# Will this change to a Trainium2 kernel pass its check?

The kernel runs 3 model parts in a row (gptneo, yuan, nllbd) on the 8 cores of one Trainium2 chip. It is written with Tile and Bass and kept as a source tree under src/, which a build step joins into one file. The check builds it, runs it in the instruction-level simulator with the race detector on, and compares the outputs with a reference. The source before the change passes.

## The change

~~~diff
--- a/src/common/consts.py
+++ b/src/common/consts.py
@@ -9,7 +9,7 @@
         self.mask = place("mask", [P, P], BF16, 768)
         self.ones = place("ones", [P, P], BF16, 1024)
         nc.vector.memset(self.ones[:], 1.0)
-        self.block = place("block", [P, 4], FP32, 2080)
+        self.block = place("block", [P, 8], FP32, 2080)
         self.minus_half = place("minus_half", [P, 1], FP32, 2048)
         self.spare = place("spare", [P, 1], FP32, 3136)
         nc.vector.memset(self.minus_half[:], -0.5)
@@ -20,5 +20,5 @@
         nc = env.nc
         nc.gpsimd.memset(self.mask[:], 0.0)
         nc.gpsimd.affine_select(out=self.mask[:], in_=self.mask[:], compare_op=ALU.is_ge, fill=MASKED, base=0, pattern=[[-1, P]], channel_multiplier=1)
-        nc.vector.tensor_reduce(out=self.block[:], in_=self.eye32[:].rearrange("p (c s) -> p c s", c=4), axis=AX.X, op=ALU.add)
+        nc.vector.tensor_reduce(out=self.block[:], in_=self.eye32[:].rearrange("p (c s) -> p c s", c=8), axis=AX.X, op=ALU.add)
 
--- a/src/gptneo/hand.py
+++ b/src/gptneo/hand.py
@@ -43,7 +43,7 @@
         turned = env.arena.bank(f"neo_out{h}", 6 + h, [P, CORES, P], BF16)
         for r in range(CORES):
             nc.tensor.transpose(turned[:, r, :], stream_block(gath, r, h), env.consts.eye[:])
-        evac.copy(nc, "act" if h else "dve", whole[:, h, :, :], turned[:])
+        evac.copy(nc, "act", whole[:, h, :, :], turned[:])
     return whole
 def store(env, whole):
     return env.nc.sync.dma_start(out=env.outs[0][:, :], in_=whole[:].rearrange("p h r n -> p (h r n)"))
--- a/src/schedule.py
+++ b/src/schedule.py
@@ -20,7 +20,7 @@
 from src.yuan import keys, rope, scores, soft, values
 from src.yuan import project as yuan_project
 from src.yuan import weights as yuan_weights
-from src.yuan.config import HEADS, KEY_PIECES, PIECES, STAGES
+from src.yuan.config import HEADS, KEY_PIECES, OCTS, PIECES, STAGES
 from src.yuan.plan import PLAN as YUAN
 ALL = {ENGINE.SP, ENGINE.PE, ENGINE.Activation, ENGINE.DVE, ENGINE.Pool}
 def run(tc, ins, outs):
@@ -58,7 +58,7 @@
     trig = rope.angles(env, yuan, second)
     output_bias = weights.residual_biases(env, nllbd, second)
     yuan_project.fold_gain(env, second, qkv, 0, 16)
-    env.warm.spin(84)
+    env.warm.spin(50)
     small = yuan("small")
     by_head, turned = [], 0
     def turn(n):
@@ -71,7 +71,7 @@
             turned += 1
             if len(stages) < KEY_PIECES:
                 stages.append(yuan_weights.load_keys(env, yuan, len(stages)))
-    own, gath = neo_hand.settle(env, neo, got, second, parts)
+    own, gath = own_gath = neo_hand.settle(env, neo, got, second, parts)
     turn(9)
     banks = yuan_project.banks(env)
     rstd = yuan_project.scale(env, gath, small)
@@ -93,16 +93,14 @@
     weights.load(env, nllbd, tiles, "w_a", "wo")
     own_scores = soft.own_scores(env, yuan, q, k, small)
     p, diag = soft.weights(env, yuan, scores.by_sequence(env, yuan, raw), own_scores, small)
-    pz = soft.turn(env, yuan, p)
+    spread, pz = soft.turn(env, p), yuan("pz")
+    soft.spread(env, pz, spread, 0, OCTS // 4)
+    soft.spread(env, pz, spread, OCTS // 4, OCTS)
     mix = values.bank(env)
     for g in range(PIECES):
         values.piece(env, mix, vals[g], pz, g)
         if g == 0:
             values.new_position(env, mix, v_new, diag)
-        if g == PIECES // 2:
-            whole = neo_hand.output(env, neo, gath)
-        if g >= PIECES - 4:
-            env.warm.spin(2)
     mixT = values.finish(env, yuan, mix)
     part = yuan_hand.project(env, yuan, mixT, wo, 0)
     got = yuan_hand.scatter(env, yuan, part, 0)
@@ -114,7 +112,8 @@
     yuan_hand.settle(env, got, own, mine, 0)
     gath = yuan_gath = yuan_hand.announce(env, yuan, got, own, mine)
     center.subtract(env, mid, mean)
-    env.warm.spin(18)
+    whole = neo_hand.output(env, neo, own_gath[1])
+    env.warm.spin(6)
     raw = attend.banks(env, "a", P)
     attend.masks(env, raw, env.consts.mask[:])
     out = project.product(env, gath, mid, "a", (0, 1, 4))
@@ -135,11 +134,12 @@
     memT = nllbd("memT")
     for i in range(SB):
         memory.turn(env, nllbd, tiles, i, memT)
+    kcT = memory.keys(env, nllbd, tiles, memT, second.col("nllbd_b_ck"))
     mid = center.gains(env, nllbd, second, tiles, "c")
     x, gath = hand.settle(env, nllbd, got, base, "a")
     mean, bias = fold("c", mid)
     center.subtract(env, mid, mean)
-    kcT = memory.keys(env, nllbd, tiles, memT, second.col("nllbd_b_ck"))
+    vc = memory.values(env, nllbd, tiles, memT)
     out = project.product(env, gath, mid, "c", (0,))
     small, arrived = project.scale(env, nllbd, gath, "c")
     base = hand.base(env, nllbd, x[:], output_bias["c"], "c")
@@ -150,7 +150,7 @@
     raw = attend.banks(env, "c", SB * P)
     attend.scores(env, raw, qT, kcT)
     p = attend.soft(env, nllbd, raw, small, "c")
-    vc = memory.values(env, nllbd, tiles, memT)
+    env.warm.spin(6)
     mixT = attend.mixed(env, nllbd, p, [vc[:, i, :] for i in range(SB)], second.col("nllbd_b_cv"), "c")
     part = hand.project(env, nllbd, "c", lambda n: [(mixT[:], tiles["wco"][:, n * 512 : (n + 1) * 512])])
     got = hand.scatter(env, nllbd, part, "c")
--- a/src/yuan/config.py
+++ b/src/yuan/config.py
@@ -20,11 +20,12 @@
 KEY_PIECES = HEADS * PAST // POSITIONS
 STAGES = 8
 PASSING, SHORT = 7, 1024
-RUN = 4
-BLOCKS = 4
+RUN = 8
+SEQUENCES = 4
+BLOCKS = SEQUENCES * HEADS
 ROWS = P // BLOCKS
-QUADS = P * HEADS // BLOCKS
-PIECE = 4
-PIECES = QUADS // PIECE
+OCTS = P // SEQUENCES
+PIECE = 2
+PIECES = OCTS // PIECE
 QKV_PIECE = 4
 
--- a/src/yuan/plan.py
+++ b/src/yuan/plan.py
@@ -1,6 +1,6 @@
 from src.common.arena import KB
 from src.common.kinds import BF16, CORES, FP32, P
-from src.yuan.config import BLOCKS, E, HE, HEADS, KD, KEY_PIECES, PAST, PIECE, PIECES, POSITIONS, QKV_PIECE, QUADS, RUN, STAGES
+from src.yuan.config import BLOCKS, E, HE, HEADS, KD, KEY_PIECES, PAST, PIECE, PIECES, POSITIONS, QKV_PIECE, OCTS, RUN, STAGES
 PLAN = {
     "cos": ([P, 64], FP32, "const", 2368),
     "sin": ([P, 64], FP32, "const", 2624),
@@ -13,7 +13,7 @@
     "qT": ([P, P, HEADS], BF16, "act", 5 * KB + 512),
     "scores": ([P, HEADS, P], FP32, "act", 6 * KB),
     "p": ([P, HEADS, PAST], BF16, "act", 7 * KB),
-    "pz": ([P, QUADS, RUN, BLOCKS], BF16, "act", 8 * KB + 512),
+    "pz": ([P, OCTS, RUN, BLOCKS], BF16, "act", 20 * KB),
     "diag": ([P, HEADS, P], BF16, "act", 10 * KB + 512),
     "mixT": ([P, HEADS, P], BF16, "act", 11 * KB),
     "small": ([P, 32], FP32, "act", 11 * KB + 512),
--- a/src/yuan/soft.py
+++ b/src/yuan/soft.py
@@ -1,6 +1,6 @@
 from src.common.kinds import ACT, ALU, AX, BF16, P
 from src.common.softmax import exponentials, normalise, row_shift
-from src.yuan.config import BLOCKS, HEADS, QUADS, ROWS, RUN, SCALE
+from src.yuan.config import HEADS, ROWS, RUN, SCALE, SEQUENCES
 def own_scores(env, place, q, k, small):
     mine, scratch = small[:, 2:4], place("scratch")
     for h in range(HEADS):
@@ -26,18 +26,20 @@
     for h in range(HEADS):
         nc.gpsimd.tensor_scalar(out=diag[:, h, :], in0=env.consts.eye32[:], scalar1=mine[:, h : h + 1], scalar2=None, op0=ALU.mult)
     return p, diag
-def turn(env, place, p):
-    pz = place("pz")
+def turn(env, p):
     turned = env.arena.bank("yuan_p_turned", 4, [P, RUN, P], BF16)
     runs = p[:].rearrange("b h (s j) -> b j (h s)", j=RUN)
-    for j in range(RUN):
-        for u in range(2):
-            env.nc.tensor.transpose(turned[u * P // 2 : (u + 1) * P // 2, j, :], runs[:, j, :], env.consts.eye[:])
-    rows = turned[:].rearrange("p j (q u) -> p q j u", u=2)
-    for u in range(2):
-        wide = rows[:, :, :, u].unsqueeze(3).to_broadcast([P, QUADS, RUN, HEADS])
-        mine = env.consts.block[:, u * HEADS : (u + 1) * HEADS].unsqueeze(1).unsqueeze(1).to_broadcast([P, QUADS, RUN, HEADS])
-        env.nc.vector.tensor_tensor(out=pz[:, :, :, u * HEADS : (u + 1) * HEADS], in0=wide, in1=mine, op=ALU.mult)
-    assert BLOCKS * ROWS == P
-    return pz
+    rows = HEADS * ROWS
+    for u in range(SEQUENCES):
+        for j in range(RUN):
+            env.nc.tensor.transpose(turned[u * rows : (u + 1) * rows, j, :], runs[:, j, :], env.consts.eye[:])
+    return turned
+def spread(env, pz, turned, first, last):
+    n = last - first
+    rows = turned[:].rearrange("p j (q u) -> p q j u", u=SEQUENCES)
+    for u in range(SEQUENCES):
+        cut = slice(u * HEADS, (u + 1) * HEADS)
+        wide = rows[:, first:last, :, u].unsqueeze(3).to_broadcast([P, n, RUN, HEADS])
+        mine = env.consts.block[:, cut].unsqueeze(1).unsqueeze(1).to_broadcast([P, n, RUN, HEADS])
+        env.nc.vector.tensor_tensor(out=pz[:, first:last, :, cut], in0=wide, in1=mine, op=ALU.mult)
 
--- a/src/yuan/values.py
+++ b/src/yuan/values.py
@@ -6,11 +6,11 @@
 def piece(env, mix, vals, pz, g):
     out = mix[:].rearrange("p b h -> p (b h)")
     for q in range(PIECE):
-        quad = g * PIECE + q
+        at = g * PIECE + q
         for j in range(RUN):
             first = g == 0 and q == 0 and j == 0
             last = g == PIECES - 1 and q == PIECE - 1 and j == RUN - 1
-            env.nc.tensor.matmul(out[:, quad * BLOCKS : (quad + 1) * BLOCKS], lhsT=vals[:, q, j, :], rhs=pz[:, quad, j, :], start=first, stop=last, skip_group_check=True)
+            env.nc.tensor.matmul(out[:, at * BLOCKS : (at + 1) * BLOCKS], lhsT=vals[:, q, j, :], rhs=pz[:, at, j, :], start=first, stop=last, skip_group_check=True)
 def new_position(env, mix, v_new, diag):
     for h in range(HEADS):
         env.nc.tensor.matmul(mix[:, :, h], lhsT=v_new[:, h, :], rhs=diag[:, h, :], start=False, stop=False, skip_group_check=True)
--- a/src/yuan/weights.py
+++ b/src/yuan/weights.py
@@ -1,5 +1,5 @@
 from src.common.kinds import P
-from src.yuan.config import HEADS, KD, PAST, PASSING, PIECE, POSITIONS, QKV_PIECE, RUN, SHORT
+from src.yuan.config import HEADS, KD, PAST, PASSING, PIECE, POSITIONS, QKV_PIECE, RUN, SEQUENCES, SHORT
 def load_qkv(env, place):
     chunks = []
     for i in range(KD // QKV_PIECE):
@@ -20,7 +20,8 @@
     return env.stream.load(tile, (tile[:], src), run=SHORT if g < PASSING else None)
 def load_values(env, place, g):
     tile = place(f"vals{g}")
-    src = env.ins["yuan_v_past"][g * PIECE * 2 : (g + 1) * PIECE * 2]
-    src = src.rearrange("(q u) h (s j) e -> (u h s) q (j e)", u=2, j=RUN)
+    n = PIECE * SEQUENCES
+    src = env.ins["yuan_v_past"][g * n : (g + 1) * n]
+    src = src.rearrange("(q u) h (s j) e -> (u h s) q (j e)", u=SEQUENCES, j=RUN)
     return env.stream.load(tile, (tile[:].rearrange("p q j e -> p q (j e)"), src))
 
~~~

## Review

The change enlarges the block tile, moves pz to another offset of the act region, splits soft.turn, and moves neo_hand.output, memory.keys and memory.values in src/schedule.py. In which order does src/schedule.py issue these steps?

~~~text
$ cat -n src/schedule.py | sed -n '26,105p'
26	def run(tc, ins, outs):
27	    with tc.sbuf_pool(name="arena", bufs=1) as sbuf, tc.psum_pool(name="banks", bufs=1) as psum:
28	        env = Env(tc, ins, outs, Arena(sbuf, psum))
29	        env.stream, env.exchange = Stream(env), Exchange(env)
30	        with tc.manual_schedule(engines=ALL):
31	            layers(env)
32	def layers(env):
33	    nc = env.nc
34	    neo, yuan, nllbd = (Placer(env.arena, name, plan) for name, plan in (("neo", NEO), ("yuan", YUAN), ("nllbd", NLLBD)))
35	    x = neo("x")
36	    env.stream.load(x, (x[:], env.ins["gptneo_x"][:, :]))
37	    first, second = Table(env, "first", 0, 5), Table(env, "second", 1024, 5)
38	    first.add("gptneo_g_m", "gptneo_b_m", "gptneo_b_up")
39	    second.add("gptneo_b_down", "yuan_g_a", "yuan_cos", "yuan_sin")
40	    for block in COLUMNS:
41	        second.add(f"nllbd_g_{block}", f"nllbd_b_{block}", *(f"nllbd_{b}" for b in BIASES[block]))
42	    second.add("nllbd_b_ck", "nllbd_b_cv", "nllbd_b_o", "nllbd_b_co", "nllbd_b_down")
43	    first.load()
44	    ups, downs = neo_weights.load_up(env, neo), neo_weights.load_down(env, neo, second.as_load())
45	    qkv = yuan_weights.load_qkv(env, yuan)
46	    env.consts, env.warm = Consts(env), Warm(env)
47	    pid = nc.gpsimd.partition_id()
48	    xn = neo_norm.scales(env, neo, x)
49	    first.turn(halves=False)
50	    hT = neo_norm.turn(env, neo, first, xn)
51	    env.consts.later(env)
52	    hidT = neo_up.run(env, neo, first, hT, ups)
53	    stages = [yuan_weights.load_keys(env, yuan, g) for g in range(STAGES)]
54	    part = neo_down.run(env, neo, hidT, downs)
55	    got = neo_hand.scatter(env, neo, part)
56	    second.turn()
57	    parts = neo_hand.own_parts(env, neo, x, second, pid)
58	    trig = rope.angles(env, yuan, second)
59	    output_bias = weights.residual_biases(env, nllbd, second)
60	    yuan_project.fold_gain(env, second, qkv, 0, 16)
61	    env.warm.spin(84)
62	    small = yuan("small")
63	    by_head, turned = [], 0
64	    def turn(n):
65	        nonlocal turned
66	        for _ in range(n):
67	            h = turned // (KEY_PIECES // HEADS)
68	            if h == len(by_head):
69	                by_head.append(yuan(f"keys{h}"))
70	            keys.turn(env, by_head[h], stages[turned], turned)
71	            turned += 1
72	            if len(stages) < KEY_PIECES:
73	                stages.append(yuan_weights.load_keys(env, yuan, len(stages)))
74	    own, gath = neo_hand.settle(env, neo, got, second, parts)
75	    turn(9)
76	    banks = yuan_project.banks(env)
77	    rstd = yuan_project.scale(env, gath, small)
78	    yuan_project.blocks(env, banks, gath, qkv, 0, 16)
79	    turn(2)
80	    held = rope.tiles(yuan)
81	    q = rope.rotate(env, held, banks[0], rstd, trig, 0)
82	    v_new = yuan_project.new_values(env, yuan, banks[1], rstd)
83	    turn(3)
84	    qT = rope.turn_queries(env, yuan, q)
85	    k = rope.rotate(env, held, banks[0], rstd, trig, 1)
86	    raw = scores.banks(env)
87	    scores.head(env, raw, by_head[0], qT, 0)
88	    turn(2)
89	    wo = yuan_weights.load_out(env, yuan)
90	    vals = [yuan_weights.load_values(env, yuan, g) for g in range(PIECES)]
91	    scores.head(env, raw, by_head[1], qT, 1)
92	    tiles = {}
93	    weights.load(env, nllbd, tiles, "w_a", "wo")
94	    own_scores = soft.own_scores(env, yuan, q, k, small)
95	    p, diag = soft.weights(env, yuan, scores.by_sequence(env, yuan, raw), own_scores, small)
96	    pz = soft.turn(env, yuan, p)
97	    mix = values.bank(env)
98	    for g in range(PIECES):
99	        values.piece(env, mix, vals[g], pz, g)
100	        if g == 0:
101	            values.new_position(env, mix, v_new, diag)
102	        if g == PIECES // 2:
103	            whole = neo_hand.output(env, neo, gath)
104	        if g >= PIECES - 4:
105	            env.warm.spin(2)
~~~

Lines 74 to 105 show that the old output step reads gath at line 103, inside the values loop, with gath bound at line 74. What follows from line 105 to the end, where the change puts the output step and memory.keys and memory.values?

~~~text
$ cat -n src/schedule.py | sed -n '105,184p'
105	            env.warm.spin(2)
106	    mixT = values.finish(env, yuan, mix)
107	    part = yuan_hand.project(env, yuan, mixT, wo, 0)
108	    got = yuan_hand.scatter(env, yuan, part, 0)
109	    mid = center.gains(env, nllbd, second, tiles, "a")
110	    part = yuan_hand.project(env, yuan, mixT, wo, 1)
111	    fold = lambda block, mid: (center.means(env, nllbd, mid, block), center.biases(env, nllbd, second, tiles, block))
112	    mean, bias = fold("a", mid)
113	    mine = yuan("own")
114	    yuan_hand.settle(env, got, own, mine, 0)
115	    gath = yuan_gath = yuan_hand.announce(env, yuan, got, own, mine)
116	    center.subtract(env, mid, mean)
117	    env.warm.spin(18)
118	    raw = attend.banks(env, "a", P)
119	    attend.masks(env, raw, env.consts.mask[:])
120	    out = project.product(env, gath, mid, "a", (0, 1, 4))
121	    small, arrived = project.scale(env, nllbd, gath, "a")
122	    rest = part
123	    base = hand.base(env, nllbd, mine[:, 0, :], output_bias["a"], "a")
124	    env.stream.hold(arrived)
125	    weights.load(env, nllbd, tiles, "mem", "wck", "wcv", "w_c")
126	    held = project.scaled(env, nllbd, out, small, "a")
127	    qT = attend.turn(env, nllbd, "qT_a", held[:, 0, :], bias[:, 0:1], 5, "dve")
128	    kT = attend.turn(env, nllbd, "kT_a", held[:, 1, :], bias[:, 1:2], 6, "act")
129	    attend.scores(env, raw, qT, kT, masked=True)
130	    p = attend.soft(env, nllbd, raw, small, "a")
131	    env.warm.spin(8)
132	    mixT = attend.mixed(env, nllbd, p, [held[:, 2, :]], bias[:, 2:3], "a")
133	    part = hand.project(env, nllbd, "a", lambda n: [(mixT[:], tiles["wo"][:, n * 512 : (n + 1) * 512])])
134	    got = hand.scatter(env, nllbd, part, "a")
135	    memT = nllbd("memT")
136	    for i in range(SB):
137	        memory.turn(env, nllbd, tiles, i, memT)
138	    mid = center.gains(env, nllbd, second, tiles, "c")
139	    x, gath = hand.settle(env, nllbd, got, base, "a")
140	    mean, bias = fold("c", mid)
141	    center.subtract(env, mid, mean)
142	    kcT = memory.keys(env, nllbd, tiles, memT, second.col("nllbd_b_ck"))
143	    out = project.product(env, gath, mid, "c", (0,))
144	    small, arrived = project.scale(env, nllbd, gath, "c")
145	    base = hand.base(env, nllbd, x[:], output_bias["c"], "c")
146	    env.stream.hold(arrived)
147	    weights.load(env, nllbd, tiles, "wco", "w_m", "down")
148	    held = project.scaled(env, nllbd, out, small, "c")
149	    qT = attend.turn(env, nllbd, "qT_c", held[:, 0, :], bias[:, 0:1], 4, "dve")
150	    raw = attend.banks(env, "c", SB * P)
151	    attend.scores(env, raw, qT, kcT)
152	    p = attend.soft(env, nllbd, raw, small, "c")
153	    vc = memory.values(env, nllbd, tiles, memT)
154	    mixT = attend.mixed(env, nllbd, p, [vc[:, i, :] for i in range(SB)], second.col("nllbd_b_cv"), "c")
155	    part = hand.project(env, nllbd, "c", lambda n: [(mixT[:], tiles["wco"][:, n * 512 : (n + 1) * 512])])
156	    got = hand.scatter(env, nllbd, part, "c")
157	    mid = center.gains(env, nllbd, second, tiles, "m")
158	    mean = center.means(env, nllbd, mid, "m")
159	    env.warm.spin(6)
160	    x, gath = hand.settle(env, nllbd, got, base, "c")
161	    bias = center.biases(env, nllbd, second, tiles, "m")
162	    center.subtract(env, mid, mean)
163	    env.warm.spin(14)
164	    out = project.product(env, gath, mid, "m", (0, 1))
165	    small, arrived = project.scale(env, nllbd, gath, "m")
166	    base = hand.base(env, nllbd, x[:], output_bias["m"], "m")
167	    late = yuan_hand.scatter(env, yuan, rest, 1)
168	    wait_for(env.tc, neo_hand.store(env, whole).ins, arrived, "out_0 leaves the DMA engines to the exchange")
169	    held = project.scaled(env, nllbd, out, small, "m")
170	    hidT = hidden.turn(env, nllbd, held, bias)
171	    part = hand.project(env, nllbd, "m", lambda n: [(hidT[:, c, :], tiles["down"][:, c, n * 512 : (n + 1) * 512]) for c in range(4)])
172	    got = hand.scatter(env, nllbd, part, "m")
173	    first = yuan_hand.output(env, yuan, yuan_gath)
174	    yuan_hand.settle(env, late, own, mine, 1)
175	    rest = yuan_hand.gather_rest(env, yuan, mine)
176	    yuan_hand.store(env, first, rest)
177	    env.warm.spin(10)
178	    hand.finish(env, nllbd, got, base)
~~~

The output step moves to line 117, after yuan_hand.announce at line 115 and after the scatter at line 108, so the gathered gptneo buffer must still be live there. Where does src/gptneo/hand.py place gath, whole and the banks, and on which engines do the copies run?

~~~text
$ cat -n src/gptneo/hand.py | sed -n '1,60p'
1	from concourse import bass
2	from src.common import evac
3	from src.common.handoff import columns_sum, rows_sum, stream_block
4	from src.common.softmax import preload_exp
5	from src.common.kinds import ACT, BF16, CORES, P
6	from src.gptneo.config import HALVES
7	flat = lambda t: t[:].rearrange("p h n -> p (h n)")
8	def own_parts(env, place, x, table, pid):
9	    copy = env.nc.gpsimd.tensor_copy
10	    xown, pick = place("xown"), place("pick")
11	    for h in range(HALVES):
12	        at = table.at["gptneo_b_down"] + h * CORES
13	        copy(out=xown[:, h, :], in_=x[:, bass.ds(pid * P + h * P * CORES, P)])
14	        copy(out=pick[:, h : h + 1], in_=env.consts.eye[:, bass.ds(pid + at, 1)])
15	    return xown, pick
16	def scatter(env, place, part):
17	    got = place("got")
18	    env.exchange.scatter(got[:], part[:])
19	    return got
20	def settle(env, place, got, table, parts):
21	    nc, eye = env.nc, env.consts.eye
22	    xown, pick = parts
23	    own, msg, square = place("own"), place("msg"), place("square")
24	    total = env.arena.bank("neo_total", 0, [P, HALVES, P])
25	    turned = env.arena.bank("neo_own_turned", 1, [P, HALVES, P])
26	    out = msg[:, 0:128].bitcast(BF16).rearrange("p (h n) -> p h n", h=HALVES)
27	    for h in range(HALVES):
28	        half, bias = got[:, :, h * P : (h + 1) * P], pick[:, h : h + 1].to_broadcast([P, P])
29	        rows_sum(env, total[:, h, :], half, [(eye[:], xown[:, h, :]), (bias, table.rows[:])], clears=h == 0)
30	    nc.vector.tensor_copy(out=own[:], in_=total[:])
31	    nc.scalar.activation(out=square[:], in_=flat(own), func=ACT.Square, accum_out=msg[:, 128:129])
32	    preload_exp(env)
33	    for h in range(HALVES):
34	        half, bias = got[:, :, h * P : (h + 1) * P], pick[:, h : h + 1].to_broadcast([P, P])
35	        columns_sum(env, turned[:, h, :], half, [(xown[:, h, :], eye[:]), (table.rows[:], bias)], clears=h == 0)
36	        evac.copy(nc, "dve", out[:, h, :], turned[:, h, :])
37	    gath = place("gath")
38	    env.exchange.gather(gath[:], msg[:])
39	    return own, gath
40	def output(env, place, gath):
41	    nc, whole = env.nc, place("whole")
42	    for h in range(HALVES):
43	        turned = env.arena.bank(f"neo_out{h}", 6 + h, [P, CORES, P], BF16)
44	        for r in range(CORES):
45	            nc.tensor.transpose(turned[:, r, :], stream_block(gath, r, h), env.consts.eye[:])
46	        evac.copy(nc, "act" if h else "dve", whole[:, h, :, :], turned[:])
47	    return whole
48	def store(env, whole):
49	    return env.nc.sync.dma_start(out=env.outs[0][:, :], in_=whole[:].rearrange("p h r n -> p (h r n)"))
~~~

The new pz occupies 20 KB onward in the act region. Which plans and direct placements in src name the act region and the arena banks, with their offsets?

~~~text
$ grep -rnE '"act"|place\(|Placer|arena\.(bank|place|tile)|\.bank\(' src
src/gptneo/down.py:6:    banks = [env.arena.bank(f"neo_y{n}", 2 + n, [P, 4, P]) for n in range(4)]
src/gptneo/down.py:10:    part = place("part")
src/gptneo/down.py:13:        evac.copy(nc, "act" if n % 2 else "dve", part[:, first : first + 4, half * P : (half + 1) * P], banks[n][:])
src/gptneo/norm.py:7:    stats, mv, rstd, shift = place("stats"), place("mv"), place("rstd"), place("shift")
src/gptneo/norm.py:11:    xn = place("xn")
src/gptneo/norm.py:18:    hT = place("hT")
src/gptneo/norm.py:20:        turned = env.arena.bank(f"neo_turned{i}", 6 + i, [P, 8, P], BF16)
src/gptneo/norm.py:27:            evac.affine(nc, "dve" if j % 2 else "act", hT[:, k, :], turned[:, j, :], gain, bias)
src/gptneo/hand.py:10:    xown, pick = place("xown"), place("pick")
src/gptneo/hand.py:17:    got = place("got")
src/gptneo/hand.py:23:    own, msg, square = place("own"), place("msg"), place("square")
src/gptneo/hand.py:24:    total = env.arena.bank("neo_total", 0, [P, HALVES, P])
src/gptneo/hand.py:25:    turned = env.arena.bank("neo_own_turned", 1, [P, HALVES, P])
src/gptneo/hand.py:37:    gath = place("gath")
src/gptneo/hand.py:41:    nc, whole = env.nc, place("whole")
src/gptneo/hand.py:43:        turned = env.arena.bank(f"neo_out{h}", 6 + h, [P, CORES, P], BF16)
src/gptneo/hand.py:46:        evac.copy(nc, "act" if h else "dve", whole[:, h, :, :], turned[:])
src/gptneo/plan.py:5:    "x": ([P, D], BF16, "act", 0),
src/gptneo/plan.py:6:    "xn": ([P, D], BF16, "act", 4 * KB),
src/gptneo/plan.py:7:    "hT": ([P, KD, P], BF16, "act", 8 * KB),
src/gptneo/plan.py:8:    "hidT": ([P, KU, P], BF16, "act", 12 * KB),
src/gptneo/plan.py:9:    "part": ([P, CORES, OWN], BF16, "act", 14 * KB),
src/gptneo/plan.py:10:    "got": ([P, CORES, OWN], BF16, "act", 18 * KB),
src/gptneo/plan.py:11:    "xown": ([P, 2, P], BF16, "act", 22 * KB),
src/gptneo/plan.py:12:    "pick": ([P, 2], BF16, "act", 22 * KB + 512),
src/gptneo/plan.py:13:    "own": ([P, 2, P], BF16, "act", 24 * KB),
src/gptneo/plan.py:14:    "square": ([P, OWN], FP32, "act", 24 * KB + 512),
src/gptneo/plan.py:15:    "msg": ([P, 129], FP32, "act", 25 * KB + 512),
src/gptneo/plan.py:16:    "gath": ([P, CORES, 129], FP32, "act", 26 * KB + 512),
src/gptneo/plan.py:17:    "whole": ([P, 2, CORES, P], BF16, "act", 30 * KB + 640),
src/gptneo/plan.py:18:    "stats": ([P, 4, 6], FP32, "act", 34 * KB + 640),
src/gptneo/plan.py:19:    "mv": ([P, 2], FP32, "act", 34 * KB + 736),
src/gptneo/plan.py:20:    "rstd": ([P, 1], FP32, "act", 34 * KB + 768),
src/gptneo/plan.py:21:    "shift": ([P, 1], FP32, "act", 34 * KB + 800),
src/gptneo/up.py:5:    banks = [env.arena.bank(f"neo_pre{i}", i, [P, 4, P], FP32) for i in range(2)]
src/gptneo/up.py:10:    hidT = place("hidT")
src/gptneo/weights.py:6:        tile = place(f"up{k}")
src/gptneo/weights.py:13:    chunks = [place(f"down{c}") for c in range(KU)]
src/nllbd/hand.py:6:    out, out16 = place(f"base_{block}"), place(f"base16_{block}")
src/nllbd/hand.py:12:    part = place(f"part_{block}")
(189 lines in all)
~~~

src/gptneo/plan.py puts gath at 26 KB + 512, own at 24 KB, got at 18 KB, xown at 22 KB and pick at 22 KB + 512; the new pz from 20 KB overlaps got and xown. Hazards: pz over those tiles, gath overwritten before the late output, the enlarged block tile in const, banks 6 and 7. What does src/yuan/plan.py place from 20 KB to 30 KB?

~~~text
$ cat -n src/yuan/plan.py | sed -n '1,60p'
1	from src.common.arena import KB
2	from src.common.kinds import BF16, CORES, FP32, P
3	from src.yuan.config import BLOCKS, E, HE, HEADS, KD, KEY_PIECES, PAST, PIECE, PIECES, POSITIONS, QKV_PIECE, QUADS, RUN, STAGES
4	PLAN = {
5	    "cos": ([P, 64], FP32, "const", 2368),
6	    "sin": ([P, 64], FP32, "const", 2624),
7	    "nsin": ([P, 64], FP32, "const", 2880),
8	    "wo": ([P, HEADS, 2048], BF16, "wo", 0),
9	    "rot_a": ([P, 4, E], FP32, "act", 0),
10	    "rot_b": ([P, 4, E], FP32, "act", 2 * KB),
11	    "qk": ([P, 4, E], BF16, "act", 4 * KB),
12	    "v_new": ([P, HEADS, E], BF16, "act", 5 * KB),
13	    "qT": ([P, P, HEADS], BF16, "act", 5 * KB + 512),
14	    "scores": ([P, HEADS, P], FP32, "act", 6 * KB),
15	    "p": ([P, HEADS, PAST], BF16, "act", 7 * KB),
16	    "pz": ([P, QUADS, RUN, BLOCKS], BF16, "act", 8 * KB + 512),
17	    "diag": ([P, HEADS, P], BF16, "act", 10 * KB + 512),
18	    "mixT": ([P, HEADS, P], BF16, "act", 11 * KB),
19	    "small": ([P, 32], FP32, "act", 11 * KB + 512),
20	    "scratch": ([P, E], FP32, "act", 2 * KB),
21	    "part0": ([P, CORES, P], BF16, "act", 12 * KB),
22	    "part1": ([P, CORES, P], BF16, "act", 14 * KB),
23	    "got0": ([P, CORES, P], BF16, "act", 16 * KB),
24	    "got1": ([P, CORES, P], BF16, "act", 18 * KB),
25	    "first": ([P, CORES, P], BF16, "act", 20 * KB),
26	    "rest": ([P, CORES, P], BF16, "act", 22 * KB),
27	    "own": ([P, 2, P], BF16, "act", 35 * KB + 512),
28	    "msg": ([P, 70], FP32, "act", 36 * KB),
29	    "gath": ([P, CORES, 70], FP32, "act", 36 * KB + 320),
30	}
31	for i in range(KD // QKV_PIECE):
32	    PLAN[f"qkv{i}"] = ([P, QKV_PIECE, 3, HE], BF16, "qkv", i * QKV_PIECE * 3 * HE * 2)
33	for h in range(HEADS):
34	    PLAN[f"keys{h}"] = ([P, P, PAST], BF16, "keys", h * 32 * KB)
35	for g in range(KEY_PIECES):
36	    PLAN[f"stage{g}"] = ([P, POSITIONS, E], BF16, "big", 32 * KB + g % STAGES * 4 * KB)
37	for g in range(PIECES):
38	    PLAN[f"vals{g}"] = ([P, PIECE, RUN, E], BF16, "big", g * 4 * KB)
~~~

The block tile ends at 2080 + 8 x 4 = 2112 in const, below cos at 2368. What does src/nllbd/plan.py place in act from 20 KB to 35 KB, where neo gath, whole and the new pz of 32 x 8 x 8 x 2 = 4096 bytes lie?

~~~text
$ cat -n src/nllbd/plan.py | sed -n '1,80p'
1	from src.common.arena import KB
2	from src.common.kinds import BF16, CORES, FP32, P
3	from src.nllbd.config import COLUMNS, D, HE, KD, KU, SB, SOURCE, UNITS
4	PLAN = {
5	    "w_a": ([P, KD, 3 * HE], BF16, "keys", 0),
6	    "wo": ([P, D], BF16, "keys", 6 * KB),
7	    "w_c": ([P, KD, HE], BF16, "keys", 8 * KB),
8	    "wco": ([P, D], BF16, "keys", 10 * KB),
9	    "wck": ([P, KD, HE], BF16, "keys", 12 * KB),
10	    "wcv": ([P, KD, HE], BF16, "keys", 14 * KB),
11	    "w_m": ([P, KD, UNITS], BF16, "keys", 16 * KB),
12	    "down": ([P, KU, D], BF16, "keys", 24 * KB),
13	    "mem": ([P, SB, D], BF16, "keys", 32 * KB),
14	    "memT": ([P, KD, SOURCE], BF16, "keys", 38 * KB),
15	    "kcT": ([P, SOURCE], BF16, "keys", 44 * KB),
16	    "vc": ([P, SB, HE], BF16, "keys", 44 * KB + 768),
17	    "mid_a": ([P, KD, 3 * HE], BF16, "keys", 46 * KB),
18	    "mid_c": ([P, KD, HE], BF16, "keys", 52 * KB),
19	    "mid_m": ([P, KD, UNITS], BF16, "keys", 54 * KB),
20	    "res": ([P, 3, P], FP32, "vectors", 2 * KB),
21	    "proj_a": ([P, 3, HE], BF16, "act", 0),
22	    "proj_c": ([P, 1, HE], BF16, "act", 768),
23	    "proj_m": ([P, KU, P], BF16, "act", 1 * KB),
24	    "qT_a": ([P, P], BF16, "act", 2 * KB),
25	    "kT_a": ([P, P], BF16, "act", 2 * KB + 256),
26	    "qT_c": ([P, P], BF16, "act", 2 * KB + 512),
27	    "p_a": ([P, 2, P], BF16, "act", 4 * KB),
28	    "p_c": ([P, 2, SOURCE], BF16, "act", 4 * KB + 512),
29	    "pT_a": ([P, 2, P], BF16, "act", 6 * KB),
30	    "pT_c": ([P, 2 * SB, P], BF16, "act", 6 * KB + 512),
31	    "mixT_a": ([P, P], BF16, "act", 8 * KB),
32	    "mixT_c": ([P, P], BF16, "act", 8 * KB + 256),
33	    "hidT": ([P, KU, P], BF16, "act", 9 * KB),
34	    "last": ([P, P], BF16, "act", 10 * KB),
35	    "every": ([P, CORES, P], BF16, "qkv", 20 * KB),
36	}
37	for i, b in enumerate("acm"):
38	    at = i * 6656
39	    PLAN[f"part_{b}"] = ([P, CORES, P], BF16, "qkv", at)
40	    PLAN[f"got_{b}"] = ([P, CORES, P], BF16, "qkv", at + 2048)
41	    PLAN[f"gath_{b}"] = ([P, CORES, 70], FP32, "qkv", at + 4096)
42	    PLAN[f"msg_{b}"] = ([P, 70], FP32, "qkv", at + 6336)
43	    PLAN[f"x_{b}"] = ([P, P], FP32, "act", 26 * KB + 512 + i * 1024)
44	    PLAN[f"base_{b}"] = ([P, P], FP32, "act", 27 * KB + i * 1024)
45	    PLAN[f"base16_{b}"] = ([P, P], BF16, "act", 29 * KB + 512 + i * 256)
46	    PLAN[f"small_{b}"] = ([P, 16], FP32, "act", 30 * KB + 256 + i * 128)
47	    PLAN[f"bias_{b}"] = ([P, COLUMNS[b] // P], FP32, "act", 30 * KB + 320 + i * 128)
48	PLAN["mean_a"] = ([P, COLUMNS["a"]], BF16, "keys", 62 * KB)
49	PLAN["mean_c"] = ([P, COLUMNS["c"]], BF16, "keys", 63 * KB + 512)
50	PLAN["mean_m"] = ([P, COLUMNS["m"]], BF16, "act", 24 * KB + 512)
~~~

Neo gath covers 27136 to 27136 + 8 x 129 x 4 = 31264 in act; bias_a of src/nllbd/plan.py begins at 30 x 1024 + 320 = 31040, inside it, and schedule line 112 calls center.biases before the moved output. Does src/nllbd/center.py place bias_a there, and what writes it?

~~~text
$ cat -n src/nllbd/center.py | sed -n '1,45p'
1	from src.common import evac
2	from src.common.kinds import ALU, CORES, P
3	from src.nllbd.config import BIASES, COLUMNS, D
4	def gains(env, place, table, tiles, block):
5	    out = place(f"mid_{block}")
6	    for r in range(CORES):
7	        gain = table.col(f"nllbd_g_{block}", r)
8	        env.nc.vector.tensor_scalar(out=out[:, r, :], in0=tiles[f"w_{block}"][:, r, :], scalar1=gain, scalar2=None, op0=ALU.mult)
9	    return out
10	def means(env, place, scaled, block):
11	    n = COLUMNS[block]
12	    raw = env.arena.bank(f"nllbd_mean_{block}", 6, [P, n])
13	    for r in range(CORES):
14	        env.nc.tensor.matmul(raw[:], lhsT=env.consts.ones[:], rhs=scaled[:, r, :], start=r == 0, stop=r == CORES - 1)
15	    out = place(f"mean_{block}")
16	    evac.scaled(env.nc, "act", out[:], raw[:], 1.0 / D)
17	    return out
18	def biases(env, place, table, tiles, block):
19	    nc = env.nc
20	    n = COLUMNS[block] // P
21	    raw = env.arena.bank(f"nllbd_bias_{block}", 7, [P, n])
22	    for i in range(n):
23	        for r in range(CORES):
24	            nc.tensor.matmul(raw[:, i : i + 1], lhsT=tiles[f"w_{block}"][:, r, i * P : (i + 1) * P], rhs=table.col16(f"nllbd_b_{block}", r), start=i == 0 and r == 0, stop=r == CORES - 1, skip_group_check=True)
25	    out = place(f"bias_{block}")
26	    own = table.col(f"nllbd_{BIASES[block][0]}", 0, n)
27	    nc.vector.tensor_tensor(out=out[:], in0=raw[:], in1=own, op=ALU.add)
28	    return out
29	def subtract(env, scaled, mean):
30	    wide = mean[:].unsqueeze(1).to_broadcast(list(scaled.shape))
31	    env.nc.vector.tensor_tensor(out=scaled[:], in0=scaled[:], in1=wide, op=ALU.subtract)
32	    return scaled
~~~

src/nllbd/center.py lines 25 to 27 place bias_a and write it by nc.vector. How an overlapping placement is treated decides whether the outcome is a bad read or a deadlock. The documents may describe what Tile does with a tile whose offset lies in one still in use. Which pages in docs speak of release, overlap, deadlock or stale tiles?

~~~text
$ grep -rnE '[Oo]verlap|[Dd]eadlock|[Rr]eleas|offset' docs
(library or docs, not printed)
~~~

The formula in stream_block gives the byte range that each transpose of the output step reads in gath. At which words does src/common/handoff.py put half 1 of a core block?

~~~text
$ cat -n src/common/handoff.py | sed -n '1,30p'
1	from src.common.kinds import ALU, BF16, CORES, P
2	def rows_sum(env, total, got, extra=(), clears=True):
3	    pairs = [(env.consts.eye[:], got[:, r, :]) for r in range(CORES)] + [(lhs, rhs) for lhs, rhs in extra]
4	    for i, (lhs, rhs) in enumerate(pairs):
5	        env.nc.tensor.matmul(total, lhsT=lhs, rhs=rhs, start=clears and i == 0, stop=i == len(pairs) - 1, skip_group_check=True)
6	def columns_sum(env, total, got, extra=(), clears=True):
7	    pairs = [(got[:, r, :], env.consts.eye[:]) for r in range(CORES)] + [(lhs, rhs) for lhs, rhs in extra]
8	    for i, (lhs, rhs) in enumerate(pairs):
9	        env.nc.tensor.matmul(total, lhsT=lhs, rhs=rhs, start=clears and i == 0, stop=i == len(pairs) - 1, skip_group_check=True)
10	def add_residual(env, out, total, residual):
11	    env.nc.vector.tensor_tensor(out=out, in0=total, in1=residual, op=ALU.add)
12	def stream_block(gathered, core, half=0):
13	    at = half * P // 2
14	    return gathered[:, core, at : at + P // 2].bitcast(BF16)
~~~

In src/common/handoff.py half 1 of core 7 is 27136 + 7 x 516 + 256 = 31004 to 31260, which contains bias_a at 31040. docs/SKILL.md line 169 names programming-models/02-tile.md. Where in docs is pool.tile with an explicit offset described?

~~~text
$ grep -rnE 'pool\.tile\(.*offset|offset=N|tile_follow|same bytes|slot' docs/trainium-docs/programming-models
(library or docs, not printed)
~~~

docs/trainium-docs/programming-models/02-tile.md lines 48 to 62 speak of tiles placed by offset and line 206 of the written order that must be able to run. What exactly does an overlapping first write wait for?

~~~text
$ cat -n docs/trainium-docs/programming-models/02-tile.md | sed -n '44,70p'
(library or docs, not printed)
~~~

The lines around 206 of the same page bear on the order written in a manual schedule. What does the page require of the written order in manual_schedule?

~~~text
$ cat -n docs/trainium-docs/programming-models/02-tile.md | sed -n '194,216p'
(library or docs, not printed)
~~~

Page 02-tile.md line 48 makes a tile's first write wait for the last use of each tile written earlier on its bytes, and line 206, on the order written in a manual schedule, has the compile stop with a deadlock when an instruction's slot is freed by nothing but an instruction written further on for its own engine. bias_a at line 27 of center.py reads bank 7 on nc.vector and neo_out1 takes bank 7. What does the check report for the changed kernel: a cycle between bias_a and the late transposes of gath, or something else?

## Verdict

1. The change moves neo_hand.output from the values loop (schedule.py line 103) to line 117, so gptneo gath is last read after fold("a") at line 112.
2. gath lies in act from 26 KB + 512 = 27136 for 8 x 129 x 4 = 4128 bytes, to 31264. bias_a begins at 30 KB + 320 = 31040. stream_block of core 7, half 1 covers 27136 + 7 x 516 + 256 = 31004 to 31260, so the bytes are shared.
3. Before, the transposes were written ahead of the first write of bias_a (center.py line 27), so it waited for an earlier use. Line 48 of 02-tile.md has a tile's first write wait for the last use of each tile written earlier on its bytes.
4. Now that last use is a neo_out1 transpose on bank 7. The bank belongs to nllbd_bias_a until the same nc.vector instruction at center.py line 27 has read it. That instruction waits for the transposes, and the transposes wait for it: a cycle. This risk weighs most.
5. block ends at 2112, below cos at 2368. The 4096 bytes of pz reach 24 KB, where neo own starts; got, xown and pick have their last uses in settle at line 74, and yuan first and rest come later.
6. The exchange code was not read and stays open.

Forecast: deadlock.

## The check

~~~text
tile_stack_gptneo_yuan_nllbd.py: 41 modules, 1230 lines
E   concourse.bass_interp.DeadlockException: Deadlock detected!
E   Tile nllbd_bias_a_1846 (needed by I-1847, InstTensorTensor from src/nllbd/center.py:27) is waiting for a slot of tag 'nllbd_bias_a' (without tag= or offset=, a tile's tag is its name) of pool 'arena' (bufs=1); live tiles on the bytes of that tag's free slots: neo_gath_667.
E   Tile neo_out1_1891 (needed by I-1892, InstMatmult from src/gptneo/hand.py:45) is waiting for a slot of tag 'neo_out1' (without tag= or offset=, a tile's tag is its name) of pool 'banks' (bufs=1); live tiles on the bytes of that tag's free slots: nllbd_bias_a_1821.
E   If tiles on the same bytes must be live at the same time, give one of them other bytes, for example with offset= or a larger ring window.
Core 0 deadlocked waiting for tile slot nllbd_bias_a_1846 (space=SB, bytes=4096, tag=Some("nllbd_bias_a_arena_95")) in I-1847
Core 0 deadlocked waiting for tile slot neo_out1_1891 (space=PSUM, bytes=262144, tag=Some("neo_out1_banks_98")) in I-1892
(cores stuck: [0]; every core's waits and its program are in check.log)
1 failed
~~~

## Finding the cause

The message names nllbd_bias_a waiting for neo_gath and neo_out1 waiting for the bank of nllbd_bias_a, as traced. The yuan gath tile ends at 36 x 1024 + 320 + 8 x 280 = 39424, and act ends at 39 x 1024 = 39936. Which placements in src lie from 34 KB of act upward, and would any reach 39424?

~~~text
$ grep -rnE '3[0-9] \* KB|arena\.tile\(' src
src/gptneo/plan.py:17:    "whole": ([P, 2, CORES, P], BF16, "act", 30 * KB + 640),
src/gptneo/plan.py:18:    "stats": ([P, 4, 6], FP32, "act", 34 * KB + 640),
src/gptneo/plan.py:19:    "mv": ([P, 2], FP32, "act", 34 * KB + 736),
src/gptneo/plan.py:20:    "rstd": ([P, 1], FP32, "act", 34 * KB + 768),
src/gptneo/plan.py:21:    "shift": ([P, 1], FP32, "act", 34 * KB + 800),
src/gptneo/plan.py:24:    PLAN[f"up{k}"] = ([P, UP_PIECE, UNITS], BF16, "big", 32 * KB + k * UP_PIECE * UNITS * 2)
src/nllbd/plan.py:13:    "mem": ([P, SB, D], BF16, "keys", 32 * KB),
src/nllbd/plan.py:14:    "memT": ([P, KD, SOURCE], BF16, "keys", 38 * KB),
src/nllbd/plan.py:46:    PLAN[f"small_{b}"] = ([P, 16], FP32, "act", 30 * KB + 256 + i * 128)
src/nllbd/plan.py:47:    PLAN[f"bias_{b}"] = ([P, COLUMNS[b] // P], FP32, "act", 30 * KB + 320 + i * 128)
src/common/warm.py:6:        self.zeros = env.arena.tile("warm_zeros", [P, WIDTH], BF16, "const", 3200)
src/common/arena.py:18:        ("act", 39 * KB),
src/common/arena.py:44:        return self.arena.tile(f"{self.prefix}_{name}{suffix}", shape, dtype, region, offset)
src/common/consts.py:6:        place = lambda name, shape, dtype, offset: env.arena.tile(name, shape, dtype, "const", offset)
src/common/vectors.py:6:        place = lambda what, dtype, at: env.arena.tile(f"{name}_{what}", [P, P], dtype, "vectors", offset + at)
src/yuan/plan.py:27:    "own": ([P, 2, P], BF16, "act", 35 * KB + 512),
src/yuan/plan.py:28:    "msg": ([P, 70], FP32, "act", 36 * KB),
src/yuan/plan.py:29:    "gath": ([P, CORES, 70], FP32, "act", 36 * KB + 320),
src/yuan/plan.py:34:    PLAN[f"keys{h}"] = ([P, P, PAST], BF16, "keys", h * 32 * KB)
src/yuan/plan.py:36:    PLAN[f"stage{g}"] = ([P, POSITIONS, E], BF16, "big", 32 * KB + g % STAGES * 4 * KB)
~~~

The tail of the act region is wanted as a place for the bias tiles. Which lines of src name the bias tiles and their offset?

~~~text
$ grep -rnE 'bias_\{|bias_a|bias_m|fold\(|biases\(' src
src/nllbd/plan.py:47:    PLAN[f"bias_{b}"] = ([P, COLUMNS[b] // P], FP32, "act", 30 * KB + 320 + i * 128)
src/nllbd/weights.py:7:def residual_biases(env, place, table):
src/nllbd/prepare.py:13:    mean, lift = place(f"mean_{block}"), place(f"bias_{block}")
src/nllbd/center.py:18:def biases(env, place, table, tiles, block):
src/nllbd/center.py:21:    raw = env.arena.bank(f"nllbd_bias_{block}", 7, [P, n])
src/nllbd/center.py:25:    out = place(f"bias_{block}")
src/schedule.py:59:    output_bias = weights.residual_biases(env, nllbd, second)
src/schedule.py:109:    fold = lambda block, mid: (center.means(env, nllbd, mid, block), center.biases(env, nllbd, second, tiles, block))
src/schedule.py:110:    mean, bias = fold("a", mid)
src/schedule.py:140:    mean, bias = fold("c", mid)
src/schedule.py:161:    bias = center.biases(env, nllbd, second, tiles, "m")
~~~

The grep showed the highest act tiles of the plans: yuan gath from 36 KB + 320 is the last, ending at 39424, which is 38 KB + 512, and the bias tiles have one offset, in line 47 of src/nllbd/plan.py. Does the changed kernel pass once the bias tiles begin at that free byte, with the late output step kept?

The message names two waits. nllbd_bias_a, needed by the nc.vector addition at src/nllbd/center.py line 27, waits for neo_gath on its bytes, because bias_a at 30 KB + 320 = 31040 lies in gath, 27136 to 31264. neo_out1, needed by the PE transposes at src/gptneo/hand.py line 45, waits for bank 7, held by the PSUM tile nllbd_bias_a until that same addition has read it. gath stays live until the neo_out1 transposes have read it, so each waits for the other. The change set this off by moving neo_hand.output in src/schedule.py from the values loop to a place after fold("a", mid), so that gath outlives the first write of bias_a.

~~~diff
--- a/src/nllbd/plan.py
+++ b/src/nllbd/plan.py
@@ -44,7 +44,7 @@
     PLAN[f"base_{b}"] = ([P, P], FP32, "act", 27 * KB + i * 1024)
     PLAN[f"base16_{b}"] = ([P, P], BF16, "act", 29 * KB + 512 + i * 256)
     PLAN[f"small_{b}"] = ([P, 16], FP32, "act", 30 * KB + 256 + i * 128)
-    PLAN[f"bias_{b}"] = ([P, COLUMNS[b] // P], FP32, "act", 30 * KB + 320 + i * 128)
+    PLAN[f"bias_{b}"] = ([P, COLUMNS[b] // P], FP32, "act", 38 * KB + 512 + i * 128)
 PLAN["mean_a"] = ([P, COLUMNS["a"]], BF16, "keys", 62 * KB)
 PLAN["mean_c"] = ([P, COLUMNS["c"]], BF16, "keys", 63 * KB + 512)
 PLAN["mean_m"] = ([P, COLUMNS["m"]], BF16, "act", 24 * KB + 512)
~~~

The three bias tiles lie from 39424 to at most 39424 + 2 x 128 + 16 = 39696, below 39936, and share no bytes with gath. The addition no longer waits for the transposes, and neo_out1 gets bank 7 after it. The build likely finishes and the kernel likely passes.

~~~text
tile_stack_gptneo_yuan_nllbd.py: 41 modules, 1230 lines
Relative error of output 0 in the simulator: 2.730e-03
Relative error of output 1 in the simulator: 4.072e-03
Relative error of output 2 in the simulator: 7.029e-03
1 passed
~~~

## Why

The changed src/schedule.py calls neo_hand.output after fold("a", mid), so in the written order gptneo gath is last read after bias_a is first written. In act, bias_a began at 31040, inside gath's 27136 to 31264. The addition at src/nllbd/center.py line 27 therefore waited for gath, whose transposes into neo_out1 (src/gptneo/hand.py line 45) waited for PSUM bank 7, held by the bank tile nllbd_bias_a that this same addition reads. Tile's scheduler named both waits at the build. The last run moved only the bias tiles, to 38 KB + 512, left bank 7 shared and passed; no run changed the bank alone.

What failed was writing bias_a over gath ahead of transposes that needed the bank of the PSUM tile nllbd_bias_a; what held was transposing gath first, or giving bias_a other bytes.

Read before the verdict: src/schedule.py:26-105, src/schedule.py:105-184, src/gptneo/hand.py:1-60, src/yuan/plan.py:1-60, src/nllbd/plan.py:1-80, src/nllbd/center.py:1-45, src/common/handoff.py:1-30, docs/trainium-docs/programming-models/02-tile.md:44-70, docs/trainium-docs/programming-models/02-tile.md:194-216.
